# Will this change to a Trainium2 kernel pass its check?

The kernel runs 4 model parts in a row (falcon, t5enc, olmo, t5dec) on the 8 cores of one Trainium2 chip. It is written with Tile and Bass and kept as a source tree under src/, which a build step joins into one file. The check builds it, runs it in the instruction-level simulator with the race detector on, and compares the outputs with a reference. The source before the change passes.

## The change

~~~diff
--- a/src/falcon/down.py
+++ b/src/falcon/down.py
@@ -5,62 +5,48 @@
 from src.common.planner import Later, act_us, dve_us, mm_us
 from src.common.routes import ALL_ENGINES, NEAR_ENGINES, lanes_to_rank0, to_distance
 from src.falcon.config import DC, KF, NS
-def _down_order(s):
-    if s < NS - 1:
-        return [(i, 0, DC) for i in (1, 2, 3, 0)]
-    others = lambda lo, n: [(i, lo, n) for i in (1, 2, 3)]
-    own = [(0, lo, P) for lo in range(0, DC, P)]
-    return [*others(0, 256), own[0], *others(256, 128), *others(384, 128), *own[1:]]
 def plan_down(k, s):
-    rest = k.tile(f"rest{s}", [P, DC], F32, key="rest", plus=s * 2 * KB)
+    rest = k.rest[s] = k.tile(f"rest{s}", [P, DC], F32, key="rest", plus=s * 2 * KB)
     sum_base = lambda: k.nc.vector.tensor_tensor(rest[:], k.x2[s][:], k.b_down[:], ALU.add)
-    base = k.op(f"down{s}.base", {"dve": (0.6, k.scoped(f"down{s}", sum_base))}, [k.hid_ready[s][0]], 50 + s)
-    got, done = {c: base for c in range(0, DC, P)}, []
-    for n, (i, lo, width) in enumerate(_down_order(s)):
-        bank, cut, columns = ("acc", "s0", "acc", "s1")[n % 4], slice(lo, lo + width), range(lo, lo + width, P)
-        if s == NS - 1 and not i:
-            bank = "pv" if lo < 2 * P else "acc"
-        so_far = {got[c] for c in columns}
-        if i:
-            got.update(dict.fromkeys(columns, _plan_other(k, s, i, cut, bank, rest, so_far)))
-        else:
-            done.append((lo, width, _plan_own(k, s, cut, bank, rest, so_far)))
-    return done
-def _matmuls(k, s, i, cut, acc, f0, count):
-    pairs = ((k.hid[s][:, f, :], k.w_down[i][f // 4][:, f % 4, cut]) for f in range(f0, f0 + count))
-    return accumulate(k.nc, acc.opened()[:, : cut.stop - cut.start], pairs, start=f0 == 0, stop=f0 + count == KF)
-def _plan_own(k, s, cut, bank, rest, so_far):
-    name, width = f"down{s}.0.{cut.start}", cut.stop - cut.start
+    got = k.op(f"down{s}.base", {"dve": (0.6, k.scoped(f"down{s}", sum_base))}, [k.hid_ready[s][0]], 50 + s)
+    for i, bank in ((1, "acc"), (2, "s0"), (3, "acc")):
+        k.summed, k.sent = _plan_other(k, s, i, bank)
+        if s < NS - 1:
+            add = k.scoped(f"down{s}", lambda i=i: _add(k, s, i, rest[:]))
+            got = k.op(f"down{s}.{i}.add", {"dve": (dve_us(DC), add)}, [k.sent, got], 50 + s)
+    return _plan_own(k, s, got)
+def _add(k, s, i, out):
+    return k.nc.vector.tensor_tensor(out, k.rest[s][:], k.recv[s][:, i - 1, :], ALU.add)
+def _matmuls(k, s, i, acc, f0, count):
+    pairs = ((k.hid[s][:, f, :], k.w_down[i][f // 4][:, f % 4, :]) for f in range(f0, f0 + count))
+    return accumulate(k.nc, acc.opened()[:], pairs, start=f0 == 0, stop=f0 + count == KF)
+def _plan_own(k, s, got):
+    tag, bank = f"down{s}", "s1"
     acc = Later(lambda: k.tagged(bank, (P, DC), name="down"))
     steps = []
     for f0 in range(0, KF, 4):
         needs = [k.hid_ready[s][f0 // 4], k.ready_down[0][f0 // 4]]
-        steps.append((f0, mm_us(width, 4), lambda f0=f0: _matmuls(k, s, 0, cut, acc, f0, 4), needs))
-    first, prev = k.chain(name, f"down{s}", bank, steps, 50 + s)
-    final = lambda: k.nc.vector.tensor_tensor(k.final[s][:, cut], acc[:, :width], rest[:, cut], ALU.add)
-    cost = 0.1 + dve_us(width)
-    return k.op(f"{name}.final", {"dve": (cost, k.scoped(f"down{s}", final))}, [prev, *so_far], 5, closes=[first])
-def _plan_other(k, s, i, cut, bank, rest, so_far):
-    tag, lo, width = f"down{s}", cut.start, cut.stop - cut.start
+        steps.append((f0, mm_us(DC, 4), lambda f0=f0: _matmuls(k, s, 0, acc, f0, 4), needs))
+    first, prev = k.chain(f"{tag}.0", tag, bank, steps, 50 + s)
+    out = (k.final[s] if s < NS - 1 else k.rest[s])[:]
+    final = lambda: k.nc.vector.tensor_tensor(out, acc[:], k.rest[s][:], ALU.add)
+    return k.op(f"{tag}.final", {"dve": (0.1 + dve_us(DC), k.scoped(tag, final))}, [prev, got], 5, closes=[first])
+def _plan_other(k, s, i, bank):
+    tag = f"down{s}"
     acc = Later(lambda: k.tagged(bank, (P, DC), name="down"))
-    part = k.tile(f"part{s}_{i}_{lo}", [P, width], key="part", plus=((3 * s + i - 1) * DC + lo) * 2)
+    part = k.tile(f"part{s}_{i}", [P, DC], key="part", plus=(3 * s + i - 1) * DC * 2)
     def section():
         acc.open()
         done = {("act", 1): [part, acc[:]], ("pe", 1): [k.hid[s], *k.w_down[i]]}
         with k.relay.section(f"{tag}_{i}", done) as relay:
-            relay.step("pe", _matmuls(k, s, i, cut, acc, 0, KF))
+            relay.step("pe", _matmuls(k, s, i, acc, 0, KF))
             relay.wait(k.nc.scalar, "pe", 1)
-            relay.step("act", k.nc.scalar.copy(part[:], acc[:, :width]))
+            relay.step("act", k.nc.scalar.copy(part[:], acc[:]))
     deps = [*k.hid_ready[s], *k.ready_down[i]]
-    pe = k.op(f"{tag}.{i}.{lo}", {"pe": (mm_us(width, KF), k.scoped(tag, section))}, deps, 50 + s, opens=bank)
-    copied = k.op(f"{tag}.{i}.{lo}.copy", {"act": (act_us(width), lambda: None)}, [pe], 9, closes=[pe])
-    k.summed, k.sent = pe, _to_distance(k, s, i, cut, part, copied)
-    add = lambda: k.nc.vector.tensor_tensor(rest[:, cut], rest[:, cut], k.recv[s][:, i - 1, cut], ALU.add)
-    return k.op(f"{tag}.{i}.{lo}.add", {"dve": (dve_us(width), k.scoped(tag, add))}, [k.sent, *so_far], 50 + s)
-def _to_distance(k, s, i, cut, part, copied):
-    name, engines = f"part{s}_{i}_{cut.start}", ALL_ENGINES if i == 1 else NEAR_ENGINES
-    dst = k.recv[s][:, i - 1, cut]
-    return k.exchange(name, to_distance(name, engines, i, part[:], dst), "down", [dst], [copied], 8, 3.0)
+    pe = k.op(f"{tag}.{i}", {"pe": (mm_us(DC, KF), k.scoped(tag, section))}, deps, 50 + s, opens=bank)
+    copied = k.op(f"{tag}.{i}.copy", {"act": (act_us(DC), lambda: None)}, [pe], 9, closes=[pe])
+    name, engines, dst = f"part{s}_{i}", ALL_ENGINES if i == 1 else NEAR_ENGINES, k.recv[s][:, i - 1, :]
+    return pe, k.exchange(name, to_distance(name, engines, i, part[:], dst), "down", [dst], [copied], 8, 3.0)
 def plan_rows_to_all(k, s, ready, summed, sent):
     nc, tag = k.nc, f"rows{s}"
     turned = Later(lambda: k.tagged("st", (P, DC // P, P), BF16, name="rows_t"))
@@ -84,28 +70,29 @@
     q = k.op(f"{tag}.squares", {"act": (act_us(DC), k.scoped(tag, squares))}, [ready], 8)
     o = k.op(f"{tag}.out", {"dve": (0.7, k.scoped(tag, out))}, [t, q], 5, closes=[t])
     a = k.send(tag, send, [o, sent], 5, 12.0)
-    places = {0: k.final[s][:].unsqueeze(1), **{r: t[:] for r, t in k.natural[s].items()}}
-    _to_rank0(k, s, slice(0, DC), [ready, a], places)
-def _to_rank0(k, s, cut, deps, places):
-    name, width = f"natural{s}.{cut.start}", cut.stop - cut.start
-    runs = sorted(places)
-    def place(rank):
-        first = max(r for r in runs if r <= rank)
-        return places[first][:, rank - first, cut]
-    def send():
-        sets, piece = {name: range(1, 8)}, (k.final[s][:, cut], place)
-        to_rank0(k.ex, sets, [piece], own=False, lanes=lanes_to_rank0(small=width <= P), group="rows")
+    b = k.send(f"gather{s}", lambda: _send_rows(k, s), [ready, a], 5, 4.0)
+    k.op(f"store{s}", {"sp": (0.5, k.scoped(f"store{s}", lambda: _store_rows(k, s)))}, [b], 60)
+def _place(k, s, rank):
+    first = max(r for r in k.natural[s] if r <= rank)
+    return k.natural[s][first][:, rank - first, :]
+def _send_rows(k, s):
+    pieces = [(k.final[s][:], lambda rank: _place(k, s, rank))]
+    to_rank0(k.ex, {f"natural{s}": range(1, 8)}, pieces, own=False, lanes=lanes_to_rank0(small=False), group="rows")
+def _store_rows(k, s):
     pairs = []
-    for first in runs:
-        end = first + places[first].shape[1]
+    for first, places in {**k.natural[s], 0: k.final[s][:].unsqueeze(1)}.items():
+        end = first + places.shape[1]
         for lo, hi in ((first, min(end, 4)), (max(first, 4), end)):
             if lo < hi:
                 rows = slice((2 * s + lo // 4) * P, (2 * s + lo // 4 + 1) * P)
                 dst = k.prog.outs[0][rows, :].rearrange("p (c n) -> p c n", n=DC)
-                pairs.append((dst[:, lo % 4 : lo % 4 + hi - lo, cut], places[first][:, lo - first : hi - first, cut]))
-    arrived = k.send(f"gather{s}.{cut.start}", send, deps, 5, 4.0)
-    emit = k.scoped(f"store{s}", lambda: store_rows(k.tc, pairs))
-    k.op(f"store{s}.{cut.start}", {"sp": (0.5, emit)}, [arrived], 60)
-def plan_last_rows(k, s, lo, width, ready):
-    _to_rank0(k, s, slice(lo, lo + width), [ready], {0: k.rows[:]})
+                pairs.append((dst[:, lo % 4 : lo % 4 + hi - lo, :], places[:, lo - first : hi - first, :]))
+    store_rows(k.tc, pairs)
+def last_rows(k):
+    s = NS - 1
+    for i in (1, 2, 3):
+        _add(k, s, i, (k.final[s] if i == 3 else k.rest[s])[:])
+    _send_rows(k, s)
+    _store_rows(k, s)
+    k.ex.settle_all()
 
--- a/src/falcon/plan.py
+++ b/src/falcon/plan.py
@@ -11,7 +11,7 @@
     x=92, xn=100, h=108, w_qkv=124, v=148, ka=153, qa=161, pt=169, mix=181, junk=182,
     w_up2=92, w_up3=108,
     w_down1=124, w_down2=140, recv=156, part=168, rest=181,
-    nat0=81, nat1=116, nat2=76, nat2_6=123, nat2_7=180,
+    nat0=81, nat1=116, nat2=76, nat2_6=123, nat2_7=180, nat3=56, final3=63,
 )
 BANKS = dict(acc=(0, 1), s0=(2,), s1=(3,), st=(4,), pv=(6, 7))
 def plan():
--- a/src/falcon/stages.py
+++ b/src/falcon/stages.py
@@ -3,7 +3,7 @@
 from src.common.planner import Planned
 from src.falcon.attention import plan_attention, plan_exchange_mix
 from src.falcon.config import DC, NB, NS
-from src.falcon.down import plan_down, plan_last_rows, plan_rows_to_all
+from src.falcon.down import plan_down, plan_rows_to_all
 from src.falcon.mlp import plan_load_w_down, plan_load_w_up, plan_up
 from src.falcon.oproj import plan_ln2, plan_loads_o, plan_o_proj
 from src.falcon.plan import BANKS, plan
@@ -48,32 +48,29 @@
     k.planner.run()
     k.ex.settle_all()
 def down_and_rows(k, guest, landing_sums):
-    k.rows = k.tile("rows3", [P, 8, DC], key="rows", plus=3 * 8 * KB)
     k.final = [k.tile(f"final{s}", [P, DC], key="mix_src", plus=s * KB) for s in range(NS - 1)]
-    k.final.append(k.rows[:, 0, :])
+    k.final.append(k.tile(f"final{NS - 1}", [P, DC]))
     k.turned = [k.tile(f"turned{s}", [P, DC]) for s in range(NS - 1)]
     k.sums = [k.tile(f"sums{s}", [P, 1], F32) for s in range(NS - 1)]
     k.sum_cols, k.sum_rows = ([k.tile(f"sum_{name}{s}", [P, 32]) for s in range(NS - 1)] for name in ("cols", "rows"))
     for cols in k.sum_cols:
         k.nc.gpsimd.memset(cols[:], 0.0)
-    k.landing_sums = landing_sums()
+    k.landing_sums, k.rest = landing_sums(), {}
     k.xT = [k.tile(f"xT{s}", [P, 8, DC], key="rows", plus=s * 8 * KB) for s in range(NS - 1)]
-    counts = ((("nat0", 1, 7),), (("nat1", 1, 7),), (("nat2", 1, 5), ("nat2_6", 6, 1), ("nat2_7", 7, 1)))
-    k.natural = [{first: k.tile(name, [P, n, DC]) for name, first, n in slot} for slot in counts]
+    places = {"nat0": (0, 1, 7), "nat1": (1, 1, 7), "nat2": (2, 1, 5), "nat2_6": (2, 6, 1), "nat2_7": (2, 7, 1), "nat3": (3, 1, 7)}
+    k.natural = [{} for _ in range(NS)]
+    for name, (s, first, n) in places.items():
+        k.natural[s][first] = k.tile(name, [P, n, DC])
     k.recv = [k.tile(f"recv{s}", [P, 3, DC], key="recv", plus=s * 3 * KB) for s in range(NS)]
-    k.ex.open(33, [*k.recv, k.rows, *k.xT, *k.landing_sums, *(t for slot in k.natural for t in slot.values())])
-    behind_slot = guest(k, k.up_read[NS - 1][3])
-    done = {}
+    k.ex.open(24, [*k.recv, *k.xT, *k.landing_sums, *(t for slot in k.natural for t in slot.values())])
+    behind_slot, ready = guest(k, k.up_read[NS - 1][3]), {}
     for s in range(NS):
-        for lo, width, done[s] in plan_down(k, s):
-            if s < NS - 1:
-                behind_slot(s, done[s])
-            else:
-                plan_last_rows(k, s, lo, width, done[s])
+        ready[s] = plan_down(k, s)
+        if s < NS - 1:
+            behind_slot(s, ready[s])
         if s:
-            plan_rows_to_all(k, s - 1, done[s - 1], k.summed, k.sent)
+            plan_rows_to_all(k, s - 1, ready[s - 1], k.summed, k.sent)
     k.planner.run()
-    k.ex.settle_all()
     tiles = (k.xT[i // 2][:, block(i % 2, 4), :] for i in range(6))
     k.prog.next_x = NextX([t.rearrange("p c (b t) -> p (c b) t", t=P) for t in tiles], sums=k.landing_sums)
 
--- a/src/schedule.py
+++ b/src/schedule.py
@@ -1,5 +1,6 @@
 from functools import partial
 from src.common.program import program
+from src.falcon import down as falcon_down
 from src.falcon import stages as falcon
 from src.olmo import stages as olmo
 from src.t5dec import stages as t5dec
@@ -8,7 +9,7 @@
 STAGES = (
     ("falcon", falcon.up_to_hidden),
     ("falcon", falcon.down_and_rows, ("t5enc", t5enc.plan_early), ("t5enc", t5enc.landing_sums)),
-    ("t5enc", t5enc.start),
+    ("t5enc", t5enc.start, ("falcon", falcon_down.last_rows)),
     ("t5enc", t5enc.attention),
     ("t5enc", t5enc.hidden, ("olmo", olmo.load_half), ("t5dec", t5dec.load_source)),
     ("olmo", olmo.early),
--- a/src/t5enc/plan.py
+++ b/src/t5enc/plan.py
@@ -42,7 +42,7 @@
             fixed[name], at = at, at + size
     fixed |= {"g_a": 204 * KB, "g_rows": 205 * KB - 256 - 128, "own": X_AT["olmo own"]}
     fixed |= {f"ssq_in{n}": SSQ + 512 * n for n in range(3)}
-    rest = [(204 * KB + 32, 204 * KB + 896 - 256), (184 * KB, 189 * KB), (90 * KB, 92 * KB)]
+    rest = [(204 * KB + 32, 204 * KB + 896 - 256), (184 * KB, 187 * KB), (90 * KB, 92 * KB)]
     return Plan(fixed, [(189 * KB, SSQ), (SSQ + 2 * KB, 204 * KB), *rest], BANKS)
 def plan_first_loads(e, host, after):
     nc, rows = e.nc, e.tile("g_rows", [KD, P])
@@ -69,7 +69,7 @@
     return gain
 def weight(e, which, k, cols):
     return e.w_k[k // 8][:, k % 8, cols] if which == "w_k" else {"w_q": e.w_q, "w_v": e.w_v}[which][:, k, cols]
-def rest_loads(e):
+def load_bias(e):
     ins = e.ins
     strip = lambda h: bass.AP(ins["pos_bias"], h * NB, [[1, P], [1, STRIP]])
     loads = e.filled_parts("strip", HEADS, [P, STRIP], strip, "strips")
@@ -77,6 +77,8 @@
     e.g_m = e.tile("g_m", [P, 2])
     with e.nc.allow_non_contiguous_dma(reason="256 gains, 2 per partition"):
         e.stream.load([*loads, Load(e.g_m, ins["g_m"][:].rearrange("(m p) -> p m", p=P))])
+def rest_loads(e):
+    ins = e.ins
     rows = ins["w_o"][:, :].rearrange("(r p j) n -> p r j n", p=P, j=2)
     loads = [e.filled("w_o", [P, KD, CW], rows, lambda t: t[:].rearrange("p (r j) n -> p r j n", j=2))]
     halves = lambda key, k, n, name: e.filled_parts(
--- a/src/t5enc/stages.py
+++ b/src/t5enc/stages.py
@@ -9,7 +9,7 @@
 from src.t5enc.ffn import down, ffn_unit, ffn_up, send_hid, send_out, store_out
 from src.t5enc.oproj import ffn_columns, ffn_row, ffn_row_on_pool, ffn_stats, project_o, send_xy
 from src.t5enc.plan import (
-    RINGS, attention_tiles, early_tiles, ffn_tiles, plan, plan_first_loads, rest_loads, start_tiles,
+    RINGS, attention_tiles, early_tiles, ffn_tiles, load_bias, plan, plan_first_loads, rest_loads, start_tiles,
 )
 from src.t5enc.qkv import project_qk, project_v, row_broadcast, row_stats
 class Encoder(Layer):
@@ -39,12 +39,14 @@
     e.const.make("ones")
     nc.gpsimd.memset(e.ssq[3][:], 0.0)
     zero_one(nc, e.flip[:], [([[1, P]], 1 - P, 1)])
-def start(e):
+def start(e, last_rows):
     e.nc.scalar.preload_act_table_set("natural_log_exp_and_others")
     e.ring = e.banks(RINGS["start"])
     start_tiles(e)
+    load_bias(e)
+    run(START, start_steps(e))
+    last_rows()
     rest_loads(e)
-    run(START, start_steps(e))
     for i in range(NT):
         own_blocks(e.nc.gpsimd, e.xres[:, :, block(i)], e.xT[i], e.prog.pid(e.nc.gpsimd))
 def attention(e):
~~~

## Review

The change moves the last steps of slot 3 of the falcon down stage (the adds of the received parts, the sends to rank 0 and the stores) into the t5enc start stage and places nat3 at 56 and final3 at 63 in the plan. This look is to find out how src/falcon/plan.py places the tiles and which keys lie at those offsets.

~~~text
$ cat -n src/falcon/plan.py | sed -n '1,60p'
1	from src.common.arena import X_AT, Plan
2	from src.common.config import KB
3	SBUF = dict(
4	    w_up0=0, w_up1=16,
5	    x_late=0,
6	    h_in=16,
7	    w_o=32, mix_in=48,
8	    h2=64,
9	    x2=80,
10	    mix_src=88,
11	    x=92, xn=100, h=108, w_qkv=124, v=148, ka=153, qa=161, pt=169, mix=181, junk=182,
12	    w_up2=92, w_up3=108,
13	    w_down1=124, w_down2=140, recv=156, part=168, rest=181,
14	    nat0=81, nat1=116, nat2=76, nat2_6=123, nat2_7=180,
15	)
16	BANKS = dict(acc=(0, 1), s0=(2,), s1=(3,), st=(4,), pv=(6, 7))
17	def plan():
18	    fixed = {name: at * KB for name, at in SBUF.items()}
19	    return Plan({**fixed, "rows": X_AT["t5enc"]}, [(189 * KB, 204 * KB), (91 * KB, 92 * KB)])
~~~

The printed lines place rest at 181, recv at 156, part at 168, mix_src at 88, and a free list of 189 to 204 and 91 to 92, with rows at X_AT of t5enc. They left open what the t5enc stage puts on the same kilobytes that nat3 (56), final3 (63), rest (181) and recv (156) hold. This look is to find out the fixed offsets and free ranges in src/t5enc/plan.py.

~~~text
$ cat -n src/t5enc/plan.py | sed -n '1,80p'
1	from concourse import bass
2	from src.common.arena import X_AT, Plan
3	from src.common.config import ALU, BF16, CW, D, F32, KB, KD, P, block
4	from src.common.planner import Later, dve_us
5	from src.common.stream import Load, by_blocks
6	from src.t5enc.config import (
7	    DH, FC, HEADS, NB, NF, NT, N_HID, N_NEXT, N_PB, N_PT, N_SEND, N_SN, N_XY, SSQ_GROUPS, STRIP, T,
8	)
9	SBUF = dict(
10	    w_g=0,
11	    strips=20,
12	    w_u=56,
13	    w_o=76, qt=84, kt=87,
14	    w_k=92, w_q=100, w_v=108,
15	    w_d=164,
16	)
17	MIX = 92 * KB
18	HID = (116 * KB, 126 * KB, 92 * KB, 102 * KB)
19	XYRAW = 136 * KB
20	SSQ = 189 * KB + 1344
21	SN = X_AT["olmo"]
22	PB = SN + N_SN * T * 4
23	PT = PB + N_PB * T * 2
24	BANKS = dict(pt=(0, 1), o=2, s=(4, 6))
25	RINGS = dict(start=(5, 2, 4, 3, 0, 1, 6, 7), attention=(3,), hand_over=(4, 5, 6, 7, 3), ffn=range(8))
26	def plan():
27	    fixed = {name: at * KB for name, at in SBUF.items()}
28	    for i in range(6):
29	        fixed |= {f"xy{i}": X_AT["t5enc"] + 4 * KB * i, f"mix{i}": MIX + 4 * KB * i, f"rows{i}": SN + 4 * KB * i}
30	        fixed[f"hid_all{i}"] = HID[i % N_HID]
31	    fixed |= {f"sn{n}": SN + T * 4 * n for n in range(N_SN)}
32	    fixed |= {f"pb{n}": PB + T * 2 * n for n in range(N_PB)}
33	    fixed |= {f"pt{n}": PT + T * 2 * n for n in range(N_PT)}
34	    fixed["xyraw"] = XYRAW
35	    at = 20 * KB
36	    for names, size in (
37	        (("gu0", "gu1", "gu2"), 4 * P), (("gl0", "gl1", "gl2"), 2 * P), (("rb2_0", "rb2_1"), 4 * P),
38	        (("hid0", "hid1", "hid2"), 10 * P), (("sst0", "sst1"), 512),
39	        ([f"outp{n}" for n in range(NT)], 2 * CW),
40	    ):
41	        for name in names:
42	            fixed[name], at = at, at + size
43	    fixed |= {"g_a": 204 * KB, "g_rows": 205 * KB - 256 - 128, "own": X_AT["olmo own"]}
44	    fixed |= {f"ssq_in{n}": SSQ + 512 * n for n in range(3)}
45	    rest = [(204 * KB + 32, 204 * KB + 896 - 256), (184 * KB, 189 * KB), (90 * KB, 92 * KB)]
46	    return Plan(fixed, [(189 * KB, SSQ), (SSQ + 2 * KB, 204 * KB), *rest], BANKS)
47	def plan_first_loads(e, host, after):
48	    nc, rows = e.nc, e.tile("g_rows", [KD, P])
49	    halves = e.filled_parts("w_k", 2, [P, 8, CW], lambda n: by_blocks(e.ins["w_k"][block(n, D // 2), :]), "w_k")
50	    w_q, w_v = (e.filled(name, [P, KD, CW], by_blocks(e.ins[name])) for name in ("w_q", "w_v"))
51	    e.w_k, e.w_q, e.w_v, e.g_a = [one.tile for one in halves], w_q.tile, w_v.tile, e.tile("g_a", [P, KD])
52	    emit = lambda: e.stream.soft(rows[:], e.ins["g_a"][:].rearrange("(k p) -> k p", p=P))
53	    loaded = host.op("t5enc.g_rows", {"pool": (1.0, emit)}, [after], 54, lag=16.0)
54	    turned = Later(lambda: host.tagged("st", (P, KD), BF16, name="gains_t"))
55	    turn = lambda: nc.tensor.transpose(turned.open()[:], rows[:], e.const.ident[0:KD, 0:KD])
56	    t = host.op("t5enc.turn_gains", {"pe": (0.1, turn)}, [loaded], 49, opens="st")
57	    copy = lambda: nc.vector.tensor_copy(e.g_a[:], turned[:])
58	    gains = host.op("t5enc.gains", {"dve": (0.1, copy)}, [t], 5, closes=[t])
59	    def gained(w, k, lo, n):
60	        by = e.g_a[:, k : k + n].unsqueeze(2).broadcast_to([P, n, CW])
61	        return lambda: nc.vector.tensor_tensor(w[:, lo : lo + n, :], w[:, lo : lo + n, :], by, ALU.mult)
62	    weights = ((("w_k", 0.5, halves[0], 0), ("w_k", 0.5, halves[1], 8)), (("w_q", 1.0, w_q, 0), ("w_v", 1.0, w_v, 0)))
63	    ready = {(n, k): host.load(f"t5enc.{n}{k}", size, [one], [after], prio=55) for n, size, one, k in sum(weights, ())}
64	    def gain(slot, behind):
65	        for n, _, one, k in weights[slot - 1] if slot else ():
66	            for lo in range(0, one.tile.shape[1], 2):
67	                ways = {"dve": (dve_us(2 * CW), gained(one.tile, k + lo, lo, 2))}
68	                host.op(f"t5enc.{n}{k + lo}.gained", ways, [ready[n, k], gains, behind], 95)
69	    return gain
70	def weight(e, which, k, cols):
71	    return e.w_k[k // 8][:, k % 8, cols] if which == "w_k" else {"w_q": e.w_q, "w_v": e.w_v}[which][:, k, cols]
72	def rest_loads(e):
73	    ins = e.ins
74	    strip = lambda h: bass.AP(ins["pos_bias"], h * NB, [[1, P], [1, STRIP]])
75	    loads = e.filled_parts("strip", HEADS, [P, STRIP], strip, "strips")
76	    e.bias = [one.tile for one in loads]
77	    e.g_m = e.tile("g_m", [P, 2])
78	    with e.nc.allow_non_contiguous_dma(reason="256 gains, 2 per partition"):
79	        e.stream.load([*loads, Load(e.g_m, ins["g_m"][:].rearrange("(m p) -> p m", p=P))])
80	    rows = ins["w_o"][:, :].rearrange("(r p j) n -> p r j n", p=P, j=2)
~~~

The t5enc plan places strips at 20, w_u at 56, w_d at 164 and w_o at 76, so nat3 and final3 share kilobytes with w_u, and recv 3 at 165 with w_d. This look is to find out which loads rest_loads issues and which tiles start_tiles and the others create.

~~~text
$ cat -n src/t5enc/plan.py | sed -n '80,150p'
80	    rows = ins["w_o"][:, :].rearrange("(r p j) n -> p r j n", p=P, j=2)
81	    loads = [e.filled("w_o", [P, KD, CW], rows, lambda t: t[:].rearrange("p (r j) n -> p r j n", j=2))]
82	    halves = lambda key, k, n, name: e.filled_parts(
83	        key, 2, [P, k, n], lambda half: by_blocks(ins[name][block(half, k * P), :]), key
84	    )
85	    w_g, w_u, w_d = halves("w_g", 8, FC, "w_gate"), halves("w_u", 8, FC, "w_up"), halves("w_d", 4 * NF, CW, "w_down")
86	    e.stream.load([*loads, w_g[0], w_u[0], w_g[1], w_u[1], *w_d])
87	    e.w_o = loads[0].tile
88	    e.w_g, e.w_u, e.w_d = ([one.tile for one in w] for w in (w_g, w_u, w_d))
89	def early_tiles(e):
90	    t = lambda name, shape, dtype=BF16: e.tile(name, [P, *shape], dtype)
91	    e.v, e.ssqcol, e.colf = t("v", [NT, HEADS, DH + 1]), e.tiles("ssqcol", 2, [P, 32]), t("colf", [32], F32)
92	    e.ssq.append(t("ssq_in3", [8 * 32 * len(SSQ_GROUPS[3])]))
93	    e.flip = t("flip", [P])
94	def start_tiles(e):
95	    t = lambda name, shape, dtype=BF16: e.tile(name, [P, *shape], dtype)
96	    e.xT, e.sums = e.prog.next_x.rows, e.prog.next_x.sums
97	    e.qt, e.kt = (e.tile(name, [P, 2, T]) for name in ("qt", "kt"))
98	    e.rb, e.xres = t("rb", [T], F32), t("xres", [2, T])
99	    e.mixq, e.mixt = e.tiles("mixq", 2, [P, CW]), e.tiles("mixt", 2, [P, 2 * P])
100	    e.xyp, e.sq = e.tiles("xyp", N_XY, [P, 2 * P]), e.tiles("sq", N_XY, [P, 2 * P])
101	    e.ssqrow = [t(f"ssqrow{n}", [32 * len(group)]) for n, group in enumerate(SSQ_GROUPS)]
102	    e.rowf, e.sumc = t("rowf", [32], F32), e.tiles("sumc", 2, [P, 8 * 32])
103	    e.ssx, e.rstd, e.split = t("ssx", [NT], F32), t("rstd", [NT], F32), t("split", [2 * NT])
104	    e.ssq2, e.rstd2, e.split2 = t("ssq2", [8 * NT], F32), t("rstd2", [NT], F32), t("split2", [2 * NT])
105	    e.nmax, e.rinv = t("nmax", [2 * 2 * NT], F32), t("rinv", [NT, HEADS], F32)
106	def attention_tiles(e):
107	    e.xy, e.mix = [], e.tiles("mix", 2, [P, 8, 2 * P])
108	    e.own = e.tile("own", [P, N_NEXT, CW])
109	    e.sn = e.tiles("sn", N_SN, [P, T], F32)
110	    e.pb, e.pt = e.tiles("pb", N_PB, [P, T]), e.tiles("pt", N_PT, [P, T])
111	def ffn_tiles(e):
112	    e.gu, e.gl, e.rb2 = e.tiles("gu", 3, [P, 2 * P]), e.tiles("gl", 3, [P, P]), e.tiles("rb2_", 2, [P, P], F32)
113	    e.hid, e.outp, e.sst = e.tiles("hid", N_SEND, [P, NF * P]), e.tiles("outp", NT, [P, CW]), e.tiles("sst", 2, [P, 256])
~~~

The first lines of rest_loads show the strips and g_m loads that the change splits into load_bias. This look is to find out what t5enc start does before and after the moved hook in src/t5enc/stages.py.

~~~text
$ cat -n src/t5enc/stages.py | sed -n '1,75p'
1	from src.common.config import CW, KD, P, block
2	from src.common.constants import zero_one
3	from src.common.exchange import BY_SENDER
4	from src.common.handover import NextX, own_blocks
5	from src.common.order import run
6	from src.common.program import Layer
7	from src.t5enc.attention import attend, normalize, scores, softmax, transpose_mix, transpose_p
8	from src.t5enc.config import DH, NF, NT, N_HID, N_NEXT, N_SEND, SSQ_GROUPS, T
9	from src.t5enc.ffn import down, ffn_unit, ffn_up, send_hid, send_out, store_out
10	from src.t5enc.oproj import ffn_columns, ffn_row, ffn_row_on_pool, ffn_stats, project_o, send_xy
11	from src.t5enc.plan import (
12	    RINGS, attention_tiles, early_tiles, ffn_tiles, plan, plan_first_loads, rest_loads, start_tiles,
13	)
14	from src.t5enc.qkv import project_qk, project_v, row_broadcast, row_stats
15	class Encoder(Layer):
16	    def __init__(self, prog):
17	        super().__init__(prog, "t5enc", plan())
18	        self.rows, self.hid_all = {}, {}
19	    def next_bank(self):
20	        return self.ring.next([P, 512], name="ring")
21	def plan_early(e, host, after):
22	    early_tiles(e)
23	    gain = plan_first_loads(e, host, after)
24	    host.op("t5enc.constants", {"dve": (0.5, lambda: constants(e))}, [after], prio=95)
25	    host.op("t5enc.late_constants", {"pool": (4.0, lambda: late_constants(e))}, [after], prio=95)
26	    return gain
27	def landing_sums(e):
28	    e.ssq = [e.tile(f"ssq_in{n}", [P, 8 * 32 * len(SSQ_GROUPS[n])]) for n in range(3)]
29	    for ssq in e.ssq:
30	        e.nc.gpsimd.memset(ssq[:], 0.0)
31	    return [ssq[:, 0 : 8 * 32] for ssq in e.ssq]
32	def constants(e):
33	    nc = e.nc
34	    for col in (*e.ssqcol, e.colf):
35	        nc.vector.memset(col[:], 0.0)
36	    nc.vector.memset(e.v[:, :, :, DH : DH + 1], 1.0)
37	def late_constants(e):
38	    nc = e.nc
39	    e.const.make("ones")
40	    nc.gpsimd.memset(e.ssq[3][:], 0.0)
41	    zero_one(nc, e.flip[:], [([[1, P]], 1 - P, 1)])
42	def start(e):
43	    e.nc.scalar.preload_act_table_set("natural_log_exp_and_others")
44	    e.ring = e.banks(RINGS["start"])
45	    start_tiles(e)
46	    rest_loads(e)
47	    run(START, start_steps(e))
48	    for i in range(NT):
49	        own_blocks(e.nc.gpsimd, e.xres[:, :, block(i)], e.xT[i], e.prog.pid(e.nc.gpsimd))
50	def attention(e):
51	    attention_tiles(e)
52	    e.ex.open(24, [*e.mix, *e.ssq, e.own])
53	    attention_banks(e)
54	    e.ring = e.banks(RINGS["attention"])
55	    e.s = [e.bank("s", [P, 1024], n=n) for n in range(2)]
56	    run(ATTENTION, attention_steps(e))
57	def hidden(e, halves, sources):
58	    attention_banks(e)
59	    ffn_tiles(e)
60	    e.steps = {**attention_steps(e), **feed_forward_steps(e), "L": halves, "E": sources}
61	    e.ring = e.banks(RINGS["hand_over"])
62	    run(HAND_OVER, e.steps)
63	    e.ring = e.banks(RINGS["ffn"])
64	    run(HIDDEN, e.steps)
65	def rows(e, next_transposes):
66	    e.prog.next_x = NextX([e.rows[i][:].rearrange("p r c -> p (r c)") for i in range(N_NEXT)], e.own)
67	    e.prog.next_x.behind = e.hid_all[NT - 1][:]
68	    run(ROWS, {**e.steps, "I": next_transposes})
69	def last_stores(e):
70	    run(LAST_STORES, e.steps)
71	def attention_banks(e):
72	    e.pt_bank, e.o_bank = [e.bank("pt", [P, 512], n=n) for n in range(2)], e.bank("o", [P, 512])
73	def start_steps(e):
74	    evacs = []
75	    return {
~~~

last_rows emits inside t5enc start after START and before the remaining rest_loads. This look is to find out how src/common/exchange.py opens landing tiles and counts increments.

~~~text
$ cat -n src/common/exchange.py | sed -n '1,80p'
1	from contextlib import ExitStack
2	import concourse.bass as bass
3	from concourse import mybir
4	from src.common.config import CHIP, ENG, N_CORES
5	from src.common.routes import ARMS, address, mask_of, rank_of
6	BY_SENDER = dict(repeat="R p f -> S p R f")
7	ROWS = dict(repeat="R p f -> S (R p) f")
8	SPREAD = dict(repeat="R (i j) f -> S (R i) (j f)", sizes={"i": 16, "j": 8})
9	TOKENS = dict(rearrange="R (S t) c -> S (t R) c")
10	TOKENS_STACKED = dict(rearrange="R (S t) c -> S (R t) c")
11	OWN_SENDS = "own sends"
12	class Group:
13	    def __init__(self, slot):
14	        self.slot, self.due, self.sources = slot, dict.fromkeys(range(N_CORES), 0), {r: [] for r in range(N_CORES)}
15	class Exchange:
16	    def __init__(self, tc):
17	        self.tc, self.cc = tc, None
18	    def open(self, slots, landing, alternate=False):
19	        self.close()
20	        self.landing, self.block = [t[:] for t in landing], ExitStack()
21	        self.cc = self.block.enter_context(
22	            self.tc.collective(
23	                replica_groups=CHIP, sems=slots, shared_outs=self.landing, alternate_barrier_sems=alternate
24	            )
25	        )
26	        self.slots, self.owed, self.groups, self.sent, self.over, self.taken = {}, {}, {}, {}, [], 0
27	    def close(self):
28	        if self.cc is not None:
29	            self.settle_all()
30	            assert self.taken == len(self.cc.sems) and not self.owed, (self.taken, list(self.owed))
31	            self.block.close()
32	            self.cc = None
33	    def land(self, *tiles):
34	        self.landing.extend(t[:] for t in tiles)
35	    def slot(self, name):
36	        if name not in self.slots:
37	            if self.over and name[0] != "settled":
38	                self.slots[name] = self.over.pop(0)
39	            else:
40	                assert self.taken < len(self.cc.sems), f"{name}: the block has {self.taken} semaphores"
41	                self.slots[name], self.taken = self.cc.sems[self.taken], self.taken + 1
42	        return self.slots[name]
43	    def reuse(self, *names):
44	        self.over += [self.slots[name] for name in names]
45	    def _group(self, name):
46	        if name not in self.groups:
47	            self.groups[name] = Group(self.slot(("settled", name)))
48	        return self.groups[name]
49	    def _owe(self, name, rank, count, aps):
50	        counts, zones = self.owed.setdefault(name, (dict.fromkeys(range(N_CORES), 0), []))
51	        counts[rank] += count
52	        zones.extend(ap for ap in aps if not any(ap is one for one in zones))
53	    def broadcast(self, name, dst, src, pattern, group=None):
54	        one = group and self._group(group)
55	        count = self.cc.remote_dma_broadcast_einops(
56	            dst, src, remote_sem=self.slot(name), local_sem=one.slot if one else None, **pattern
57	        )
58	        trigger = self.cc.last_trigger.ins
59	        self.sent.setdefault(name, []).append(trigger)
60	        self.tc.add_to_no_dep_group(OWN_SENDS, trigger)
61	        for rank in range(N_CORES):
62	            self._owe(name, rank, count, [dst])
63	            if one:
64	                one.due[rank] += self.tc.nc.gpsimd.remote_dma_broadcast_local_sem_inc
65	                one.sources[rank].append(src)
66	    def send(self, plan, group=None, then=None, engines=(ENG.Pool,), forget=False):
67	        one, seen = group and self._group(group), set()
68	        steps = {rank: plan(rank) for rank in range(N_CORES)}
69	        for rank, sends in steps.items():
70	            for name, moves in sends:
71	                self.slot(name)
72	                for lanes, _, dsts in moves:
73	                    for to, dst in dsts:
74	                        self._owe(name, to, len(lanes), [dst])
75	        for arm in self.tc.SwitchCoreId(list(engines), n=ARMS):
76	            rank = rank_of(arm)
77	            for name, moves in steps[rank]:
78	                transfers, taken = [], 0
79	                for lanes, src, dsts in moves:
80	                    mask = mask_of(lanes)
~~~

The START order around last_rows decides which engine work stands before it. This look is to find out the steps of START in src/t5enc/stages.py.

~~~text
$ cat -n src/t5enc/stages.py | sed -n '73,152p'
73	def start_steps(e):
74	    evacs = []
75	    return {
76	        "U": lambda s: row_stats(e, s),
77	        "R": lambda i: row_broadcast(e, e.split[:, 2 * i : 2 * i + 2], e.rb[:, block(i)]),
78	        "K": lambda i: evacs.append(project_qk(e, "w_k", i)),
79	        "E": lambda i: evacs.pop(0)(),
80	        "Q": lambda i: project_qk(e, "w_q", i)(),
81	        "V": lambda b: project_v(e, b)(),
82	    }
83	START = "K0 K1 U0 R0 E0 U1 R1 E1 K2 R2 E2 K3 R3 E3 U2 K4 R4 E4 K5 R5 E5 Q0 V0"
84	ATTENTION = """
85	    S0 Q2 S1 Q1 P0 V5 S2 V1 P1 V4 S3 V3 P2 S4 V2 P3 S5 A0 Q3 A1 N0 P4 M0 A2 P5 S6 Q4 S7 A3 N1
86	    Q5 P6 M1 S8 A4 P7 A5 S9 N2 O0 P8 A6 X0 S10 H1 A7 M2 N3 P9 S11 O1
87	"""
88	HAND_OVER = """
89	    A8 M3 A9 N4 P10 P11 X1 M4 A10 A11 F0.0 N5 O2 O3 M5
90	"""
91	HIDDEN = """
92	    F0.1 X2 F0.2 F0.3 X3 O4 O5 E0 E1 E2 X4 F0.4 L0 X5 G1 L1 G2 L2 D0 G3 L3 D1 G4 W0 G5 W1
93	"""
94	ROWS = "D2 D3 I0 D4 I1 D5"
95	LAST_STORES = "W2 W3 W4 W5"
96	def attention_steps(e):
97	    def unit(u):
98	        scores(e, u)
99	        softmax(e, u)
100	    def transposes(u):
101	        transpose_p(e, u, 0)
102	        transpose_p(e, u, 1)
103	    def mix(i):
104	        transpose_mix(e, i)
105	        if i >= 2:
106	            e.mix.append(e.tile(f"mix{i}", [P, 8, 2 * P]))
107	            e.ex.land(e.mix[i])
108	        e.ex.broadcast(f"mix{i}", e.mix[i][:], e.mixt[i % 2][:], BY_SENDER)
109	        if i != 1:
110	            e.ex.arrive(f"mix{i}")
111	    def output(i):
112	        if i == 0:
113	            e.xyraw = e.tile("xyraw", [P, 2, T])
114	        project_o(e, i)
115	    return {
116	        "S": unit,
117	        "P": transposes,
118	        "A": lambda u: attend(e, u),
119	        "N": lambda i: normalize(e, i),
120	        "M": mix,
121	        "H": lambda i: e.ex.arrive(f"mix{i}", hold=True),
122	        "V": lambda b: project_v(e, b)(),
123	        "Q": lambda i: project_qk(e, "w_q", i)(),
124	        "O": output,
125	        "X": lambda i: send_xy(e, i),
126	    }
127	def feed_forward_steps(e):
128	    later = [lambda: None]
129	    def up(i, j):
130	        if j == 0:
131	            ffn_columns(e, 0)
132	            ffn_stats(e, 0)
133	        activate, gate = ffn_up(e, i, j)
134	        if j == 0:
135	            ffn_row(e, 0)
136	        later.pop()()
137	        activate()
138	        later.append(gate)
139	        if j == 2:
140	            ffn_columns(e, 1)
141	            ffn_stats(e, 1)
142	        if j == NF - 1:
143	            later.pop()()
144	            send_hid(e, i)
145	    def unit(i):
146	        if i == 1:
147	            ffn_row(e, i)
148	        if i >= N_SEND:
149	            e.ex.settle(f"hidden{i % N_SEND}")
150	        ffn_unit(e, i)
151	        if i + 1 < NT:
152	            ffn_stats(e, i + 1)
~~~

Hazards named: t5enc start tiles kt (87) and the free 90 to 92 range over sources final0 to final2 once settle_all moves behind START; nat3 and final3 under w_u; recv3 under w_d; the slot count 24. This look is to find out what the settle functions wait for and release.

~~~text
$ cat -n src/common/exchange.py | sed -n '78,139p'
78	                transfers, taken = [], 0
79	                for lanes, src, dsts in moves:
80	                    mask = mask_of(lanes)
81	                    assert not mask & taken, (name, rank, lanes)
82	                    taken |= mask
83	                    to = []
84	                    for core, dst in dsts:
85	                        rid, pnc = address(arm, core, mask)
86	                        to.append(bass.Dst(dst, rid=rid, pnc=pnc, write_sem=self.slot(name).sem))
87	                    transfers.append(bass.RemoteDMATransfer(dma_engine_mask=mask, srcs=[src], dsts=to))
88	                    if one and rank not in seen:
89	                        one.sources[rank].append(src)
90	                sent = self.cc.remote_dma_fused(transfers, local_sem=one.slot if one else None)
91	                if forget:
92	                    self.tc.declare_no_dep(sent.ins, group=OWN_SENDS, reason="no bytes in common with them")
93	                if one and rank not in seen:
94	                    one.due[rank] += taken.bit_count()
95	            seen.add(rank)
96	            if then:
97	                then(rank)
98	    def arrive(self, name, aps=None, hold=False):
99	        counts, zones = self.owed.pop(name)
100	        assert len(set(counts.values())) == 1, (name, counts)
101	        return self.cc.wait_inc(
102	            self.slot(name), counts[0], acquire=zones if aps is None else aps, block_collective=hold
103	        )
104	    def arrive_at(self, rank, name, aps):
105	        return self.cc.wait_inc(self.slot(name), self.owed[name][0][rank], acquire=aps)
106	    def forget_owed(self, names):
107	        for name in names:
108	            self.owed.pop(name, None)
109	    def exchange(self, name, dst, src, pattern, group=None):
110	        self.broadcast(name, dst, src, pattern, group)
111	        return self.arrive(name)
112	    def settle(self, name):
113	        group = self.groups[name]
114	        due, group.due = group.due, dict.fromkeys(range(N_CORES), 0)
115	        sources, group.sources = group.sources, {r: [] for r in range(N_CORES)}
116	        if len(set(due.values())) == 1:
117	            every = []
118	            for ap in (ap for r in range(N_CORES) for ap in sources[r]):
119	                if not any(ap is one for one in every):
120	                    every.append(ap)
121	            self._settled(group, due[0], every)
122	        elif any(due.values()):
123	            for arm in self.tc.SwitchCoreId([ENG.Pool], n=ARMS):
124	                self._settled(group, due[rank_of(arm)], sources[rank_of(arm)])
125	    def _settled(self, group, count, sources):
126	        if count:
127	            self.cc.wait_inc(group.slot, count, acquire_for_writing=sources, block_collective=True)
128	    def settle_all(self, but=()):
129	        for name in self.groups:
130	            if name not in but:
131	                self.settle(name)
132	    def forget(self, name, inst):
133	        for trigger in self.sent[name]:
134	            every = mybir.DependencyQuery.ANY_SYNC
135	            self.tc.declare_no_dep(inst.ins, trigger, query=every, reason="the arrivals cover this core's own block")
136	        return inst
137	    def forget_all(self, inst):
138	        self.tc.declare_no_dep(inst.ins, group=OWN_SENDS, reason="the arrivals cover this core's own block")
139	        return inst
~~~

The slot count rests on the names that the sends use. This look is to find out the lines of plan_rows_to_all in src/falcon/down.py between the two hunks, and those of _to_rank0, with their groups and waits.

~~~text
$ cat -n src/falcon/down.py | sed -n '76,110p'
76	    def send():
77	        columns_to_all(k.ex, tag, k.xT[s][:], k.turned[s][:], group="rows")
78	        k.ex.arrive(tag)
79	        landing = k.landing_sums[s].rearrange("p (r c) -> p r c", r=8)
80	        for n in range(2):
81	            columns_to_all(k.ex, f"sums{s}", landing[n:P:32], k.sum_rows[s][n:P:32, :], group="rows")
82	        k.ex.arrive(f"sums{s}", [k.landing_sums[s]])
83	    t = k.op(f"{tag}.turn", {"pe": (mm_us(P, 4), k.scoped(tag, turn))}, [ready, summed], 49, opens="st")
84	    q = k.op(f"{tag}.squares", {"act": (act_us(DC), k.scoped(tag, squares))}, [ready], 8)
85	    o = k.op(f"{tag}.out", {"dve": (0.7, k.scoped(tag, out))}, [t, q], 5, closes=[t])
86	    a = k.send(tag, send, [o, sent], 5, 12.0)
87	    places = {0: k.final[s][:].unsqueeze(1), **{r: t[:] for r, t in k.natural[s].items()}}
88	    _to_rank0(k, s, slice(0, DC), [ready, a], places)
89	def _to_rank0(k, s, cut, deps, places):
90	    name, width = f"natural{s}.{cut.start}", cut.stop - cut.start
91	    runs = sorted(places)
92	    def place(rank):
93	        first = max(r for r in runs if r <= rank)
94	        return places[first][:, rank - first, cut]
95	    def send():
96	        sets, piece = {name: range(1, 8)}, (k.final[s][:, cut], place)
97	        to_rank0(k.ex, sets, [piece], own=False, lanes=lanes_to_rank0(small=width <= P), group="rows")
98	    pairs = []
99	    for first in runs:
100	        end = first + places[first].shape[1]
101	        for lo, hi in ((first, min(end, 4)), (max(first, 4), end)):
102	            if lo < hi:
103	                rows = slice((2 * s + lo // 4) * P, (2 * s + lo // 4 + 1) * P)
104	                dst = k.prog.outs[0][rows, :].rearrange("p (c n) -> p c n", n=DC)
105	                pairs.append((dst[:, lo % 4 : lo % 4 + hi - lo, cut], places[first][:, lo - first : hi - first, cut]))
106	    arrived = k.send(f"gather{s}.{cut.start}", send, deps, 5, 4.0)
107	    emit = k.scoped(f"store{s}", lambda: store_rows(k.tc, pairs))
108	    k.op(f"store{s}.{cut.start}", {"sp": (0.5, emit)}, [arrived], 60)
109	def plan_last_rows(k, s, lo, width, ready):
110	    _to_rank0(k, s, slice(lo, lo + width), [ready], {0: k.rows[:]})
~~~

Sizes such as T, HEADS, N_XY, NT and SSQ_GROUPS decide the placement in the shrunken free ranges. This look is to find out their values in src/t5enc/config.py.

~~~text
$ grep -rnE = src/t5enc/config.py
2:T, FF = 768, 5120
3:NT = T // P
4:HEADS, DH = 4, 64
5:FC = FF // N_CORES
6:NF = FC // P
7:RMS_EPS = 1e-6
8:NB = 2 * T - 1
9:STRIP = T + (NT - 1) * P
10:N_SN, N_PB, N_PT = 2, 4, 8
11:N_XY = 3
12:N_HID = 4
13:N_SEND = 3
14:SSQ_GROUPS = ((0,), (1,), (2, 3), (4, 5))
15:N_NEXT = 2
17:    cols = (None, ALL8)
~~~

The first t5enc work after the falcon stage decides how early kt, rb, sumc and others are written. This look is to find out what project_qk, row_stats and row_broadcast read and write in src/t5enc/qkv.py.

~~~text
$ cat -n src/t5enc/qkv.py | sed -n '1,45p'
1	from src.common.config import ALU, AX, CW, D, KD, P, block
2	from src.common.norms import in_two, inv_root, inv_root_act, times_rows
3	from src.common.pe import accumulate, column_to_all, project_T
4	from src.t5enc.config import DH, HEADS, RMS_EPS
5	from src.t5enc.plan import weight
6	def row_stats(e, s):
7	    two, columns = slice(2 * s, 2 * s + 2), e.sumc[s % 2]
8	    e.nc.vector.transpose(*(t.rearrange("p (r c) -> p r c", c=32) for t in (columns[:], e.sums[s])))
9	    by_tile = columns[:].rearrange("p (g r c) -> p g r c", g=2, c=32)[:, :, :, 0:2]
10	    e.nc.vector.tensor_reduce(out=e.ssx[:, two], in_=by_tile, axis=AX.XY, op=ALU.add)
11	    split = e.split[:, 4 * s : 4 * s + 4].rearrange("p (i n) -> p i n", n=2)
12	    inv_root_act(e.nc, e.rstd[:, two], e.ssx[:, two], 1.0 / D, RMS_EPS)
13	    in_two(e.nc.vector, split, e.rstd[:, two])
14	def rows_of(e, col, out_rows):
15	    e.nc.vector.transpose(e.rowf[:], col[:])
16	    for q in range(4):
17	        e.nc.gpsimd.partition_broadcast(
18	            out_rows[:, 32 * q : 32 * q + 32], e.rowf[32 * q : 32 * q + 1, :], channels=P
19	        )
20	def rstd_of(e, ssq, rstd, split=None):
21	    inv_root(e.nc, rstd, ssq, 1.0 / D, RMS_EPS, e.const.minus_half[:, 0:1])
22	    if split is not None:
23	        in_two(e.nc.gpsimd, split, rstd)
24	def row_broadcast(e, split, out_row):
25	    bank = e.next_bank()
26	    column_to_all(e.nc, bank[:, 0:P], [split[:, n : n + 1] for n in range(2)], e.const.ident[:])
27	    e.nc.vector.tensor_copy(out_row, bank[:, 0:P])
28	def project_qk(e, which, i):
29	    bank, x = e.next_bank(), lambda k: e.xT[i][:, k, :]
30	    project_T(e.nc, lambda m: bank[:, block(m)], lambda k, m: weight(e, which, k, block(m)), x)
31	    return lambda: scale_qk(e, which, i, bank)
32	def scale_qk(e, which, i, bank):
33	    nc = e.nc
34	    out = (e.qt if which == "w_q" else e.kt)[:, :, block(i)]
35	    ps = bank[:, 0 : 2 * P].rearrange("p (m t) -> p m t", m=2)
36	    if which == "w_q":
37	        rb = e.rb[:, block(i)].unsqueeze(1).broadcast_to([P, 2, P])
38	        nc.vector.scalar_tensor_tensor(out, ps[:, :, ::-1], 0.125, rb[:, :, ::-1], ALU.mult, ALU.mult)
39	    else:
40	        times_rows(nc, out, ps, e.rb[:, block(i)])
41	def project_v(e, b):
42	    bank = e.next_bank()
43	    accumulate(e.nc, bank[:, 0:CW], ((e.xT[b][:, k, :], weight(e, "w_v", k, slice(0, CW))) for k in range(KD)))
44	    values = bank[:, 0:CW].rearrange("p (h d) -> p h d", h=HEADS)
45	    return lambda: e.nc.vector.tensor_scalar(e.v[:, b, :, 0:DH], values, e.rstd[:, b : b + 1], None, ALU.mult)
~~~

Line 127 of exchange.py shows settling is a wait on a local semaphore that acquires sources for writing, and the change places it after START, while E0 writes kt, which lies at 87 to 90 over final0 at 88 and final1 at 89. First fit over the printed sizes puts sumc0 at 90, over final2 at 90. The pages may state what a write to the source of an unsettled remote DMA leads to. This look is to find out what docs say of acquire_for_writing and of local semaphores.

~~~text
$ grep -rnE 'acquire_for_writing|local_sem|local semaphore' docs
(library or docs, not printed)
~~~

The grep pointed to docs/trainium-docs/programming-models/02-tile.md line 319; it says that neither a Sync dependency added by hand nor the strict all-engine barrier covers the end of a send with a local semaphore. Open stays the settle marker naming tiles already placed over. This look is to find out what 02-tile.md says of overlapping offsets and later access.

~~~text
$ grep -rnE 'offset=|overlap|after (it|its|the tile).*(releas|replac|reus)|[Dd]eadlock' docs/trainium-docs/programming-models/02-tile.md
(library or docs, not printed)
~~~

The grep pointed to 02-tile.md lines 48 and 206: for tiles placed by offset, a first write holds until the tiles that were written there before are used for the last time; and in a manual-schedule region the compile stops when an instruction needs a pool slot whose freeing comes only from a later instruction of its own engine. Whether acquire_for_writing counts as a use stays open and is weighed as likely a use. Slots count 12 parts, 3 rows, 3 sums, 4 natural, 2 settled, which is 24. Does the changed kernel stop on a cycle between START's first writes and the later settle wait?

## Verdict

1. The change moves slot 3's adds of the received parts, its sends to rank 0, its stores and the closing settle_all from down_and_rows to last_rows, behind START.
2. Slots: 12 part names, 3 rows, 3 sums, 4 natural and 2 settled groups make 24, as opened (exchange.py lines 35 to 48).
3. Memory: nat3 (56) and final3 (63) lie under w_u (56), recv3 (165) and part (168) under w_d (164); rest_loads now follows last_rows. rest3 at 187 is spared by the range cut to 187.
4. Sources: kt lies at 87 to 90 (2 * 768 * 2 bytes), over final0 at 88 and final1 at 89, sources of the rows sends. Before, the settle_all at the end of down_and_rows settled them ahead of START. Now settle_all names them in acquire_for_writing (exchange.py line 127) after kt's first write in E0 is traced. By first fit sumc0 likely lies on final2 at 90 too, written on DVE by U0 (qkv.py line 8).
5. With tiles placed by offset, a first write holds until the tiles that were written there before are used for the last time. That last use is likely the settle wait on Pool, behind the natural3 send, which needs the DVE adds of last_rows, which stand on DVE behind START's writes: a cycle.
6. Open: whether the settle wait counts as a use. If not, the same overwrite is a data race. The cycle weighs more.

Forecast: deadlock.

## The check

~~~text
tile_stack_falcon_t5_olmo_t5dec.py: 50 modules, 3279 lines
E   concourse.bass_interp.DeadlockException: Deadlock detected!
E   Tile sumc0_11633 (needed by I-11726, InstStreamTranspose from src/t5enc/qkv.py:8) is waiting for a slot of tag 'offset=92160 bytes=512 bufs=1 align_bytes=32' of pool 'arena' (bufs=1); live tiles on the bytes of that tag's free slots: final2_6788.
E   Tile g_m_11647 (needed by I-25646, InstRemoteWaitInc from src/common/stream.py:50) is waiting for a slot of tag 'offset=93184 bytes=32 bufs=1 align_bytes=32' of pool 'arena' (bufs=1); live tiles on the bytes of that tag's free slots: sum_rows2_6801.
E   If tiles on the same bytes must be live at the same time, give one of them other bytes, for example with offset= or a larger ring window.
Core 0 deadlocked waiting for tile slot sumc0_11633 (space=SB, bytes=65536, tag=Some("offset=92160 bytes=512 bufs=1 align_bytes=32_arena_95")) in I-11726
Core 0 deadlocked waiting for tile slot g_m_11647 (space=SB, bytes=4096, tag=Some("offset=93184 bytes=32 bufs=1 align_bytes=32_arena_95")) in I-25646
(cores stuck: [0]; every core's waits and its program are in check.log)
1 failed
~~~

## Finding the cause

The scheduler stopped at the build: sumc0 waits for final2 to be freed and g_m for sum_rows2, both sources of the rows sends. This look is to find out what src/common/stream.py does at line 50 and on which engines its loads and waits stand.

~~~text
$ cat -n src/common/stream.py | sed -n '1,58p'
1	from src.common.config import P
2	from src.common.order import behind, see
3	class Load:
4	    def __init__(self, tile, src, out=None):
5	        self.tile, self.src, self.out = tile, src, tile[:] if out is None else out
6	    def ends(self):
7	        return self.out, self.src() if callable(self.src) else self.src
8	def by_rows(matrix):
9	    return matrix.rearrange("(p k) c -> p k c", p=P)
10	def by_blocks(matrix):
11	    return matrix.rearrange("(k p) c -> p k c", p=P)
12	def one_row(vector):
13	    return vector.rearrange("(o c) -> o c", o=1)
14	def on_all(vector):
15	    return vector.unsqueeze(0).broadcast_to((P, *vector.shape))
16	SMALL = 1024
17	class Stream:
18	    RING, SIDE = 16, 4
19	    def __init__(self, tc):
20	        self.tc, self.nc = tc, tc.nc
21	        sems = lambda name, count: [tc.alloc_semaphore(f"{name}{n}") for n in range(count)]
22	        self.ring, self.side = sems("ring", self.RING), sems("side", self.SIDE)
23	        self.turn = {id(self.ring): 0, id(self.side): 0}
24	    def load(self, loads, *, depth=RING, desc=None, gate=(), after=None):
25	        if gate:
26	            see(self.nc.sync, gate)
27	        section = self._section(loads, self.nc.sync, self.ring, depth, desc)
28	        if after is not None:
29	            behind(self.tc, section, after, "leave the DMA engines to what comes first")
30	        return section
31	    def load_parts(self, loads):
32	        for one in loads:
33	            out, src = one.ends()
34	            last = self.nc.sync.dma_start(out=out, in_=src)
35	        return last
36	    def aside(self, loads, queue):
37	        return self._section(loads, queue, self.side, self.SIDE, None)
38	    def soft(self, out, in_):
39	        return self.nc.gpsimd.dma_start(out=out, in_=in_)
40	    def _section(self, loads, queue, ring, depth, desc):
41	        first = self.turn[id(ring)]
42	        self.turn[id(ring)] = (first + len(loads)) % depth
43	        turns = [(ring[(first + n) % depth], one) for n, one in enumerate(loads)]
44	        ends = [one.ends() for one in loads]
45	        count, done = {}, {}
46	        for sem, one in turns:
47	            count[sem.name] = count.get(sem.name, 0) + 16
48	            done[sem, count[sem.name]] = [one.tile]
49	        count.clear()
50	        with self.tc.tile_critical(done=done, name="stream"):
51	            section = self.tc.active_crit_inst
52	            for n, ((sem, _), (out, src)) in enumerate(zip(turns, ends)):
53	                if count.get(sem.name):
54	                    queue.wait_ge(sem, count[sem.name])
55	                how = {} if desc is None else dict(max_dma_last_dim=desc)
56	                queue.dma_start(out=out, in_=src, **how).then_inc(sem, 16)
57	                count[sem.name] = count.get(sem.name, 0) + 16
58	        return section
~~~

This look is to find out which instructions check.log lists around final2, sum_rows2, sumc0 and the settle waits.

~~~text
$ grep -rnE 'final2|sum_rows2|sumc0|is waiting for|exchange.py:127' check.log
485:Core 0, ins I-12315, InstRemoteWaitInc from src/common/exchange.py:127 deadlocked waiting for instruction I-12073, InstRemoteDMAHostgenTriggerAnt from src/common/exchange.py:90 to start in instruction I-12315
486:Core 0, ins I-12315, InstRemoteWaitInc from src/common/exchange.py:127 deadlocked waiting for instruction I-12048, InstRemoteDMAHostgenTriggerAnt from src/common/exchange.py:90 to start in instruction I-12315
487:Core 0, ins I-12315, InstRemoteWaitInc from src/common/exchange.py:127 deadlocked waiting for instruction I-12199, InstRemoteDMAHostgenTriggerAnt from src/common/exchange.py:90 to start in instruction I-12315
488:Core 0, ins I-12315, InstRemoteWaitInc from src/common/exchange.py:127 deadlocked waiting for instruction I-12174, InstRemoteDMAHostgenTriggerAnt from src/common/exchange.py:90 to start in instruction I-12315
489:Core 0, ins I-12315, InstRemoteWaitInc from src/common/exchange.py:127 deadlocked waiting for instruction I-12023, InstRemoteDMAHostgenTriggerAnt from src/common/exchange.py:90 to start in instruction I-12315
490:Core 0, ins I-12315, InstRemoteWaitInc from src/common/exchange.py:127 deadlocked waiting for instruction I-11998, InstRemoteDMAHostgenTriggerAnt from src/common/exchange.py:90 to start in instruction I-12315
491:Core 0, ins I-12315, InstRemoteWaitInc from src/common/exchange.py:127 deadlocked waiting for instruction I-12149, InstRemoteDMAHostgenTriggerAnt from src/common/exchange.py:90 to start in instruction I-12315
492:Core 0, ins I-12315, InstRemoteWaitInc from src/common/exchange.py:127 deadlocked waiting for instruction I-12124, InstRemoteDMAHostgenTriggerAnt from src/common/exchange.py:90 to start in instruction I-12315
493:Core 0, ins I-12315, InstRemoteWaitInc from src/common/exchange.py:127 deadlocked waiting for instruction I-11973, InstRemoteDMAHostgenTriggerAnt from src/common/exchange.py:90 to start in instruction I-12315
494:Core 0, ins I-12315, InstRemoteWaitInc from src/common/exchange.py:127 deadlocked waiting for instruction I-12099, InstRemoteDMAHostgenTriggerAnt from src/common/exchange.py:90 to start in instruction I-12315
495:Core 0, ins I-12315, InstRemoteWaitInc from src/common/exchange.py:127 deadlocked waiting for instruction I-12074, InstRemoteWaitInc from src/common/exchange.py:105 to start in instruction I-12315
496:Core 0, ins I-12315, InstRemoteWaitInc from src/common/exchange.py:127 deadlocked waiting for instruction I-12200, InstRemoteDMAHostgenTriggerAnt from src/common/exchange.py:90 to start in instruction I-12315
497:Core 0, ins I-12315, InstRemoteWaitInc from src/common/exchange.py:127 deadlocked waiting for instruction I-12049, InstRemoteDMAHostgenTriggerAnt from src/common/exchange.py:90 to start in instruction I-12315
498:Core 0, ins I-12315, InstRemoteWaitInc from src/common/exchange.py:127 deadlocked waiting for instruction I-12024, InstRemoteWaitInc from src/common/exchange.py:105 to start in instruction I-12315
[cut]
~~~

This look is to find out the complete list of settle, settle_all and group rows uses in src/.

~~~text
$ grep -rnE 'settle\(|settle_all|group="rows"|"down", \[dst\]' src
src/common/exchange.py:29:            self.settle_all()
src/common/exchange.py:112:    def settle(self, name):
src/common/exchange.py:128:    def settle_all(self, but=()):
src/common/exchange.py:131:                self.settle(name)
src/common/planner.py:129:    def settle(self, name, group, sent, us, prio):
src/common/planner.py:131:        return self.op(name, {"pool": (0.1, self.scoped(name, lambda: self.ex.settle(group)))}, [a], prio)
src/t5dec/stages.py:80:    st.ex.settle("sends")
src/t5dec/stages.py:93:    st.ex.settle("shared")
src/olmo/stages.py:82:    s.ex.settle_all(but=["sends"])
src/falcon/stages.py:42:            after.append(k.settle(f"settle_h2_{s - 1}", "h2", k.h2_in[s - 1], 8.0, 8.5))
src/falcon/stages.py:49:    k.ex.settle_all()
src/falcon/down.py:49:    return pe, k.exchange(name, to_distance(name, engines, i, part[:], dst), "down", [dst], [copied], 8, 3.0)
src/falcon/down.py:63:        columns_to_all(k.ex, tag, k.xT[s][:], k.turned[s][:], group="rows")
src/falcon/down.py:67:            columns_to_all(k.ex, f"sums{s}", landing[n:P:32], k.sum_rows[s][n:P:32, :], group="rows")
src/falcon/down.py:80:    to_rank0(k.ex, {f"natural{s}": range(1, 8)}, pieces, own=False, lanes=lanes_to_rank0(small=False), group="rows")
src/falcon/down.py:97:    k.ex.settle_all()
src/falcon/ln1.py:104:        k.x_read.append(k.settle(f"settle_{tag}", tag, self.share[tag], 22.0, 8.5))
src/t5enc/stages.py:151:            e.ex.settle(f"hidden{i % N_SEND}")
src/t5enc/ffn.py:73:        columns_to_all(e.ex, f"rows{i}", e.rows[i][:], src, group="rows")
src/t5enc/ffn.py:74:        own_tokens(e.ex, f"own{i}", e.own[:, i, :], src, group="rows")
src/t5enc/ffn.py:77:        to_rank0(e.ex, {f"rows{i}": range(8)}, [piece], wait=hi == CW, group="rows")
~~~

stream.py lines 50 to 58 put the loads in a critical section that counts ring semaphores; check.log lists the settle wait at exchange.py line 127 behind the sends; the grep shows down.py line 97 as the settle_all that follows down_and_rows. Does a settle of the rows group ahead of START let the build and the run finish?

The message names sumc0 (offset 92160, written at src/t5enc/qkv.py line 8), waiting for final2, and g_m, waiting for sum_rows2. Both are sources of sends in group rows, and their last use is the settle wait at src/common/exchange.py line 127. The change removed k.ex.settle_all() from the end of down_and_rows and put one in last_rows (src/falcon/down.py line 97), traced after run(START). So U0's transpose on DVE waits for that settle wait; the wait stands on Pool behind the natural3 sends (exchange.py line 90); these read final3, written by the last add of last_rows on DVE, behind U0. No order satisfies this cycle. Settling rows after the planner ran frees the sources of slots 0 to 2 first.

~~~diff
--- a/src/falcon/stages.py
+++ b/src/falcon/stages.py
@@ -71,6 +71,7 @@
         if s:
             plan_rows_to_all(k, s - 1, ready[s - 1], k.summed, k.sent)
     k.planner.run()
+    k.ex.settle("rows")
     tiles = (k.xT[i // 2][:, block(i % 2, 4), :] for i in range(6))
     k.prog.next_x = NextX([t.rearrange("p c (b t) -> p (c b) t", t=P) for t in tiles], sums=k.landing_sums)
 
~~~

The build likely passes the slots of sumc0 and g_m, since final2 and sum_rows2 have their last use ahead of START. Slot 3's rows still go behind START with the second settle. The run likely passes; the most open point is another start tile over a tile still used in last_rows.

~~~text
tile_stack_falcon_t5_olmo_t5dec.py: 50 modules, 3280 lines
Relative error of output 0 in the simulator: 4.741e-03
Relative error of output 1 in the simulator: 6.374e-03
Relative error of output 2 in the simulator: 7.238e-03
Relative error of output 3 in the simulator: 8.209e-03
1 passed
~~~

## Why

The build stopped in Tile's scheduler, before any core ran. Tile sumc0, written by U0's DVE transpose (src/t5enc/qkv.py line 8), waited for final2, and g_m waited for sum_rows2; final2 and sum_rows2 are sources of sends in group rows. The change traced their settle wait (src/common/exchange.py line 127) in last_rows, on Pool behind the natural3 sends; those read final3, which the last DVE add of last_rows writes, traced behind U0. With k.ex.settle("rows") added after the planner's run in down_and_rows, the check passed. The runs do not isolate sumc0 from g_m, nor show whether kt alone would have stopped the build.

The settle of the rows sends of slots 0 to 2 was traced ahead of START in both versions that passed, and behind START in the one that stopped.

Read before the verdict: src/falcon/plan.py:1-60, src/t5enc/plan.py:1-80, src/t5enc/plan.py:80-150, src/t5enc/stages.py:1-75, src/common/exchange.py:1-80, src/t5enc/stages.py:73-152, src/common/exchange.py:78-139, src/falcon/down.py:76-110, src/t5enc/qkv.py:1-45.
